# Will this change to a Trainium2 kernel pass its check?

The kernel runs 3 model parts in a row (vith, minicpm2, bitnet) on the 8 cores of one Trainium2 chip. It is written with Tile and Bass and kept as a source tree under src/, which a build step joins into one file. The check builds it, runs it in the instruction-level simulator with the race detector on, and compares the outputs with a reference. The source before the change passes.

## The change

~~~diff
--- a/src/bitnet/chain.py
+++ b/src/bitnet/chain.py
@@ -18,13 +18,12 @@
     mixT = yield from attn.attend(env, rings, qblk, s.kT, t["b_v"], pr, raw)
     mix = open_("b_mix", [Landing("b_mixall", [128, 8, QH * MY_B])])
     mix.gather(mixT[:].rearrange("p b h -> p (b h)"))
-    yield need("rows10")
-    x2 = entry.residual(env, s.rows10)
+    yield need("x2")
     env.done("b_attn")
     yield mix.arrived()
     every = open_("b_x1", [Landing("b_every", [128, 8, oproj.SEND], view=lambda ap: ap.bitcast(oproj.F32))])
     yield need("b_wo")
-    x1 = yield from oproj.project(env, rings, every, mix.tile, t["b_wo"], x2, cols["g_m"])
+    x1 = yield from oproj.project(env, rings, every, mix.tile, t["b_wo"], s.x2, cols["g_m"])
     env.done("b_x1")
     yield every.arrived()
     hid = open_("b_hid", [Landing("b_hidall", [HM, 8, KH * 96])])
--- a/src/common/env.py
+++ b/src/common/env.py
@@ -6,6 +6,7 @@
 AXIS = mybir.AxisListType
 RANKS = 8
 P = 128
+SETTLE = 20.0
 TABLES = {"natural_log_exp_and_others": ("ln", "exp"), "exp_and_others": ("exp", "tanh"), "gelu_apprx_tanh_and_others": ("gelu", "tanh")}
 FIRST = {"ln": "natural_log_exp_and_others", "exp": "exp_and_others", "tanh": "exp_and_others", "gelu": "gelu_apprx_tanh_and_others"}
 class Env:
@@ -31,6 +32,10 @@
         if engine == "act":
             return self.nc.scalar.activation(out, in_, ACT.Copy)
         return self.nc.vector.tensor_copy(out, in_)
+    def settle(self, *tiles):
+        if self.arena.rehearsal:
+            for t in tiles:
+                t[:]._touch(SETTLE)
     def tick(self, now, *step):
         self.now, self.step = now, step
         if self.arena.rehearsal:
--- a/src/common/exchange.py
+++ b/src/common/exchange.py
@@ -1,11 +1,10 @@
 from contextlib import ExitStack
 from dataclasses import dataclass, field
 from concourse import mybir
-from src.common.env import BF16, RANKS
+from src.common.env import BF16, RANKS, SETTLE
 from src.common.weave import Pause
 GROUP = [list(range(RANKS))]
 EARLY = 2
-SETTLE = 14.0
 FIRST = 4.5
 LINK = 0.17e6
 BEHIND = 2.0
--- a/src/common/output.py
+++ b/src/common/output.py
@@ -5,6 +5,7 @@
     for group, y in ys:
         at, own, first = 16 * (group.c0 - c0), 16 * group.n, 16 * group.c0
         for g in range(2):
+            env.settle(y)
             env.nc.scalar.dma_start(out=rows[at : at + own, g * half : (g + 1) * half], in_=y[64 * g + first : 64 * g + first + own, :])
     return rows
 def gather_rows(env, name, rows, chunks, width, pad=0):
--- a/src/common/stream.py
+++ b/src/common/stream.py
@@ -4,7 +4,7 @@
 SYNC = mybir.DependencyInfo(mybir.DependencyClass.Sync, mybir.DependencyReason.DATA)
 RATE = 0.2e6
 LATENCY = 2.0
-PACE = 2.1
+PACE = 2.0
 BYTES = 2
 def columns(tile, src, parts):
     n = src.shape[-1] // parts
--- a/src/minicpm2/entry.py
+++ b/src/minicpm2/entry.py
@@ -11,6 +11,7 @@
     return xs
 def keep_input(env, source, xs, y0):
     nc = env.nc
+    env.settle(y0)
     for x, g in zip(xs, GROUPS):
         chunks = [c for c in source.chunks if c in g.chunks]
         if chunks:
--- a/src/schedule.py
+++ b/src/schedule.py
@@ -1,6 +1,7 @@
 from types import SimpleNamespace
 from src.bitnet import cache as b_cache
 from src.bitnet import chain as b_chain
+from src.bitnet import entry as b_entry
 from src.bitnet import loads as b_loads
 from src.bitnet.config import KI as B_KI
 from src.bitnet.config import SAME as B_SAME
@@ -101,9 +102,11 @@
     store_rows(env, rows0, env.outs[0], ALL, V_HALF, 4)
     rows = unfold(env, "rows_y10", [(G0, s.y1["0"])], 768)
     yield need("sent b_new")
-    s.rows10 = yield from gather_rows(env, "rows_y10", rows, 1, 1536, pad=256)
-    env.done("rows10")
-    store_rows(env, s.rows10, env.outs[1], G0, 768)
+    rows10 = yield from gather_rows(env, "rows_y10", rows, 1, 1536, pad=256)
+    yield wait(1.0)
+    s.x2 = b_entry.residual(env, rows10)
+    env.done("x2")
+    store_rows(env, rows10, env.outs[1], G0, 768)
 def outputs1(env, s):
     yield need("y1.1")
     rows = unfold(env, "rows_y11", [(G1, s.y1["1"])], 768)
@@ -116,7 +119,7 @@
     yield need("tables")
     for name, same, ki in (("m", M_SAME, M_KI), ("b", B_SAME, B_KI)):
         yield need(f"{name}_wqkv")
-        yield wait(10.0)
+        yield wait(18.0 if name == "m" else 10.0)
         if name == "m":
             m_loads.twin(env, s.tiles["m_wqkv"])
         yield from merge(env, s.tiles[f"{name}_wqkv"], s.cols[name]["g_a"], same, ki)
~~~

## Review

The diff moves the residual that fills x2 from src/bitnet/chain.py into src/schedule.py, and adds env.settle, which touches tiles during a rehearsal. Where are settle-like touches, rehearsal, rows10, x2 and residual named in src/, and which files define them?

~~~text
$ grep -rnE '_touch|rehears|rows10|\bx2\b|residual|SETTLE|PACE' src
src/schedule.py:14:from src.common.rehearsal import Ghost, Rehearsal
src/schedule.py:37:        rehearsal, paths = Rehearsal(), Paths(first, by_length)
src/schedule.py:38:        env = Env(ghost, ghost, ins, outs, Arena(rehearsal), 0, paths)
src/schedule.py:40:        runs.append((env.now, rehearsal, paths))
src/schedule.py:41:    _, rehearsal, paths = min(runs, key=lambda run: run[0])
src/schedule.py:42:    sends = plan_sections(rehearsal, SECTIONS)
src/schedule.py:44:        print("MODEL", [(k, round(t, 1)) for k, (t, _), _ in rehearsal.sends], {k: round(v, 1) for k, v in rehearsal.events.items()})
src/schedule.py:45:        print("IDLE", round(sum(i[1] for i in rehearsal.idle), 1), [(round(t, 1), round(d, 1), who) for t, d, who in rehearsal.idle if d > 1.5])
src/schedule.py:49:            program(Env(tc, tc.nc, ins, outs, Arena(rehearsal, sbuf, psum, sends), pid, paths))
src/schedule.py:75:    env.ports = Ports(env, SECTIONS, env.arena.rehearsal)
src/schedule.py:104:    s.rows10 = yield from gather_rows(env, "rows_y10", rows, 1, 1536, pad=256)
src/schedule.py:105:    env.done("rows10")
src/schedule.py:106:    store_rows(env, s.rows10, env.outs[1], G0, 768)
src/common/arena.py:60:    def __init__(self, rehearsal, sbuf=None, psum=None, sends=()):
src/common/arena.py:62:        self.rehearsal = None if sbuf else rehearsal
src/common/arena.py:63:        self.offsets = place(rehearsal.tiles) if sbuf else None
src/common/arena.py:64:        self.banks = iter(deal(rehearsal.banks)) if sbuf else None
src/common/arena.py:65:        self.sends, self.landings = sends, rehearsal.landings
src/common/arena.py:68:        if self.rehearsal:
src/common/arena.py:69:            return self.rehearsal.tile(name, shape, dtype, slots)
src/common/arena.py:75:        if self.rehearsal:
src/common/arena.py:76:            return self.rehearsal.bank(shape)
src/common/stream.py:7:PACE = 2.1
src/common/stream.py:55:        while self.credit > PACE and (self.pieces or self.paced or self.stores) and not quiet:
src/common/stream.py:56:            self.credit -= PACE
src/common/weave.py:42:    def __init__(self, rehearsal, by_length):
src/common/weave.py:43:        self.left, self.send, self.moves, needed = {}, {}, rehearsal.moves, {}
src/common/weave.py:45:        for n, i, us, pause, need in reversed(rehearsal.steps):
src/common/weave.py:49:            made = rehearsal.made.get((n, i), ())
src/common/weave.py:53:    now, vector, clock, rehearsal = env.now, 0.0, Clock(), env.arena.rehearsal
src/common/weave.py:81:            if rehearsal:
src/common/weave.py:82:                rehearsal.idle.append((now, starts[name] - now, {n: round(starts[n] - now, 1) if n in starts else one[2] for n, one in left.items()}))
src/common/weave.py:94:        if rehearsal:
src/common/weave.py:95:            rehearsal.steps.append((name, index[name], max(cost, p.vec if p.heavy else 0.0), pause, p.need))
src/common/rehearsal.py:3:        self._touch, self.shape = touch, shape
src/common/rehearsal.py:6:            if isinstance(one, Ghost) and one._touch:
src/common/rehearsal.py:7:                one._touch()
src/common/rehearsal.py:8:        return Ghost(self._touch, self.shape)
src/common/rehearsal.py:12:        return Ghost(self._touch, self.shape)
src/common/env.py:36:        if self.arena.rehearsal:
(67 lines in all)
~~~

The grep printed 40 of 67 lines: Ghost stores _touch in src/common/rehearsal.py lines 3 to 8, src/common/arena.py line 63 calls place(rehearsal.tiles), and the settle definition in the diff passes an argument to _touch. How does the Ghost's touch treat an argument, and how are a tile's life and the banks recorded?

~~~text
$ cat -n src/common/rehearsal.py | sed -n '1,75p'
1	class Ghost:
2	    def __init__(self, touch=None, shape=None):
3	        self._touch, self.shape = touch, shape
4	    def _next(self, *args, **named):
5	        for one in (self, *args, *named.values()):
6	            if isinstance(one, Ghost) and one._touch:
7	                one._touch()
8	        return Ghost(self._touch, self.shape)
9	    def __getattr__(self, name):
10	        if name.startswith("__"):
11	            raise AttributeError(name)
12	        return Ghost(self._touch, self.shape)
13	    __call__ = __getitem__ = __add__ = __radd__ = _next
14	    def __enter__(self):
15	        return self
16	    def __exit__(self, *_):
17	        return False
18	    def __iter__(self):
19	        return iter((self,))
20	class Rehearsal:
21	    def __init__(self):
22	        self.time, self.position, self.tiles, self.turns = 0.0, 0, [], {}
23	        self.sends, self.landings, self.events, self.idle = [], {}, {}, []
24	        self.steps, self.made, self.moves = [], {}, {}
25	        self.banks = []
26	    @property
27	    def now(self):
28	        return self.time, self.position
29	    def tile(self, name, shape, dtype, slots):
30	        self.position += 1
31	        self.turns[name] = turn = self.turns.get(name, -1) + 1
32	        note = {"name": name, "slot": turn % slots, "slots": slots, "shape": list(shape), "dtype": dtype, "first": self.now, "last": self.now}
33	        self.tiles.append(note)
34	        def touch(longer=0.0):
35	            self.position += 1
36	            note["last"] = max(note["last"], (self.time + longer, self.position))
37	        return Ghost(touch, list(shape))
38	    def bank(self, shape):
39	        self.position += 1
40	        life = [self.position, self.position]
41	        self.banks.append(life)
42	        def touch():
43	            self.position += 1
44	            life[1] = self.position
45	        return Ghost(touch, list(shape))
~~~

Lines 34 to 36 answer it: touch moves a tile's last to the current time plus longer; a bank's touch (lines 42 to 44) takes no argument and holds only positions. Two hazards follow: bytes shared too early for x2, rows_y10 or y, and a bank handed to settle. How does place in src/common/arena.py turn these lives into shared bytes?

~~~text
$ cat -n src/common/arena.py | sed -n '1,80p'
1	from random import Random
2	from concourse import mybir
3	from src.common.env import BF16, F32
4	CAPACITY = 212800
5	ALIGN = 32
6	START = 20.0
7	BANK, BANKS = 2048, 8
8	def size_of(note):
9	    n = mybir.dt.size(note["dtype"])
10	    for d in note["shape"][1:]:
11	        n *= d
12	    return -(-n // ALIGN) * ALIGN
13	def items_of(notes):
14	    items = {}
15	    for n in notes:
16	        key, size = (n["name"], n["slot"]), size_of(n)
17	        old = items.get(key, (0, n["first"], n["last"]))
18	        items[key] = (max(size, old[0]), min(n["first"], old[1]), max(n["last"], old[2], (START, 0)))
19	    return [(k, *v) for k, v in items.items()]
20	def place(notes, tries=400):
21	    items = items_of(notes)
22	    span = max(i[3] for i in items)[0]
23	    best = None
24	    for n in range(tries):
25	        rng = Random(n)
26	        life, noise = (n % 8) / 4, 0.0 if n < 8 else 0.6
27	        weight = lambda i: i[1] * (1 + life * (i[3][0] - i[2][0]) / span) * (1 + noise * rng.random())
28	        offsets, failed = place_in_order(sorted(items, key=lambda i: (-weight(i), i[0])))
29	        if not failed:
30	            return offsets
31	        best = failed if best is None or failed[1] < best[1] else best
32	    key, size, first, last = best
33	    raise AssertionError(f"arena: no room for {key} ({size} bytes, {first}..{last}): {crowd(items, first, last)}")
34	def place_in_order(items):
35	    done, offsets = [], {}
36	    for key, size, first, last in items:
37	        at = 0
38	        for start, end, f, l in sorted(done):
39	            if f <= last and first <= l and start < at + size and at < end:
40	                at = end
41	        if at + size > CAPACITY:
42	            return None, (key, size, first, last)
43	        done.append((at, at + size, first, last))
44	        offsets[key] = at
45	    return offsets, None
46	def crowd(items, first, last):
47	    moments = sorted({i[2] for i in items if first <= i[2] <= last} | {first})
48	    total, when = max((sum(i[1] for i in items if i[2] <= t <= i[3]), t) for t in moments)
49	    alive = sorted(((i[1], i[0][0]) for i in items if i[2] <= when <= i[3]), reverse=True)
50	    return f"{total} bytes at {when}: {alive[:24]}"
51	def deal(lives):
52	    until, banks = [-1] * BANKS, []
53	    for first, last in lives:
54	        bank = min(range(BANKS), key=lambda b: until[b])
55	        assert until[bank] < first, f"all PSUM banks are taken at {first}: {until}"
56	        until[bank] = last
57	        banks.append(bank)
58	    return banks
59	class Arena:
60	    def __init__(self, rehearsal, sbuf=None, psum=None, sends=()):
61	        self.sbuf, self.psum = sbuf, psum
62	        self.rehearsal = None if sbuf else rehearsal
63	        self.offsets = place(rehearsal.tiles) if sbuf else None
64	        self.banks = iter(deal(rehearsal.banks)) if sbuf else None
65	        self.sends, self.landings = sends, rehearsal.landings
66	        self.turns = {}
67	    def tile(self, name, shape, dtype=BF16, slots=1):
68	        if self.rehearsal:
69	            return self.rehearsal.tile(name, shape, dtype, slots)
70	        turn = self.turns[name] = self.turns.get(name, -1) + 1
71	        return self.sbuf.tile(shape, dtype, name=name, tag=f"{name}_{turn}", offset=self.offsets[name, turn % slots])
72	    def small(self, width=1, dtype=F32):
73	        return self.tile("small", [128, width], dtype, slots=48)
74	    def bank(self, use, shape, dtype=F32):
75	        if self.rehearsal:
76	            return self.rehearsal.bank(shape)
77	        turn = self.turns[use] = self.turns.get(use, -1) + 1
78	        return self.psum.tile(shape, dtype, name=f"ps_{use}", tag=f"ps_{use}_{turn}", offset=next(self.banks) * BANK)
~~~

place (lines 20 to 45) may give two items the same bytes if their recorded lives do not meet, and items_of lines 14 to 19 join the lives of one slot. SETTLE moves from src/common/exchange.py to env.py with a new value. What does the exchange use it for?

~~~text
$ cat -n src/common/exchange.py | sed -n '1,80p'
1	from contextlib import ExitStack
2	from dataclasses import dataclass, field
3	from concourse import mybir
4	from src.common.env import BF16, RANKS
5	from src.common.weave import Pause
6	GROUP = [list(range(RANKS))]
7	EARLY = 2
8	SETTLE = 14.0
9	FIRST = 4.5
10	LINK = 0.17e6
11	BEHIND = 2.0
12	LANES = 4
13	LANE = 3.0
14	@dataclass
15	class Landing:
16	    name: str
17	    shape: list
18	    dtype: object = BF16
19	    dram: bool = False
20	    view: object = None
21	    def make(self, env):
22	        if self.dram:
23	            return env.nc.dram_tensor(self.name, self.shape, self.dtype, addr_space="Shared")
24	        return env.arena.tile(self.name, self.shape, self.dtype)
25	    @property
26	    def bytes(self):
27	        n = mybir.dt.size(self.dtype)
28	        for d in self.shape:
29	            n *= d
30	        return n // 2 if self.dram else n
31	    def written(self, tile):
32	        whole = tile[tuple(slice(None) for _ in self.shape)]
33	        return self.view(whole) if self.view else whole
34	@dataclass
35	class Move:
36	    out: object
37	    src: object
38	    repeat: str = None
39	    rearrange: str = None
40	    sizes: dict = None
41	@dataclass
42	class Port:
43	    key: str
44	    landings: list
45	    ports: object = None
46	    tiles: list = field(default_factory=list)
47	    sem: object = None
48	    cc: object = None
49	    arrives: float = 0.0
50	    @property
51	    def tile(self):
52	        return self.tiles[0]
53	    def send(self, moves):
54	        self.ports.send(self, moves)
55	    def arrived(self, rank=0):
56	        return Pause(until=self.arrives, bulk=rank)
57	    def gather(self, src):
58	        out = self.landings[0].written(self.tile)
59	        self.send([Move(out, src, repeat="R p f -> S p R f")])
60	class Ports:
61	    def __init__(self, env, sizes, rehearsal=None):
62	        self.env, self.sizes, self.rehearsal = env, sizes, rehearsal
63	        self.known, self.sent, self.section, self.stack = {}, 0, -1, ExitStack()
64	        self.ends = [0.0] * LANES
65	        self.entries = {sum(sizes[: i + 1]) for i in range(len(sizes))}
66	        if rehearsal is None:
67	            self.order = env.arena.sends
68	            self.enter()
69	    def open(self, key, landings):
70	        if self.rehearsal:
71	            port = self.known[key] = Port(key, landings, self)
72	            port.first = self.rehearsal.now
73	            port.tiles = [l.make(self.env) for l in landings]
74	            port.notes = self.rehearsal.tiles[-sum(not l.dram for l in landings) :] if any(not l.dram for l in landings) else []
75	            self.rehearsal.landings[key] = landings
76	            return port
77	        return self.known.setdefault(key, Port(key, landings, self))
78	    def free(self, moves):
79	        return self.ends[min(moves, LANES) - 1 - LANES] + LANE
80	    def flight(self, moves, size):
~~~

How do the lines from 80 on open a landing, mark its send and wait for arrival?

~~~text
$ cat -n src/common/exchange.py | sed -n '80,150p'
80	    def flight(self, moves, size):
81	        for _ in range(moves):
82	            self.ends.append(max(self.ends[-1], self.free(1), self.env.now) + size / moves / LINK)
83	    def enter(self):
84	        self.section += 1
85	        start = sum(self.sizes[: self.section])
86	        keys = self.order[start : start + self.sizes[self.section]] if self.section < len(self.sizes) else []
87	        if not keys:
88	            return
89	        outs = []
90	        for key in keys:
91	            port = self.known.setdefault(key, Port(key, self.env.arena.landings[key], self))
92	            port.tiles = [l.make(self.env) for l in port.landings]
93	            outs += [l.written(t) for l, t in zip(port.landings, port.tiles)]
94	        cc = self.stack.enter_context(self.env.tc.collective(replica_groups=GROUP, shared_outs=outs, sems=len(keys), stream=f"s{self.section % 2}"))
95	        for key, sem in zip(keys, cc.sems):
96	            self.known[key].sem, self.known[key].cc = sem, cc
97	    def send(self, port, moves):
98	        self.sent += 1
99	        size = sum(l.bytes for l in port.landings)
100	        self.flight(len(moves), size)
101	        port.arrives = self.ends[-1] + FIRST + (0.0 if self.env.step[0] == "a" else BEHIND)
102	        if self.sent + EARLY in self.entries:
103	            self.flight(1, 0)
104	        self.env.done(f"sent {port.key}")
105	        if self.rehearsal:
106	            self.rehearsal.sends.append((port.key, self.rehearsal.now, port.notes))
107	            self.rehearsal.moves[self.env.step] = len(moves)
108	            for m in moves:
109	                m.out(m.src)
110	                m.src._touch(SETTLE)
111	            return
112	        assert self.order[self.sent - 1] == port.key, (self.order[self.sent - 1], port.key)
113	        total = 0
114	        for m in moves:
115	            total += port.cc.remote_dma_broadcast_einops(m.out, m.src, remote_sem=port.sem, repeat=m.repeat, rearrange=m.rearrange, sizes=m.sizes)
116	        if self.env.step[0] == "a":
117	            self.env.stream.sends = [port.cc.last_trigger]
118	        port.cc.wait_inc(port.sem, total, acquire=[l.written(t) for l, t in zip(port.landings, port.tiles)])
119	        if self.sent == sum(self.sizes[: self.section + 1]) - EARLY:
120	            self.stack.close()
121	            self.enter()
122	def plan_sections(rehearsal, sizes):
123	    assert sum(sizes) == len(rehearsal.sends), f"{len(rehearsal.sends)} sends: {[k for k, _, _ in rehearsal.sends]}"
124	    start, entry = 0, (0.0, 0)
125	    for n in sizes:
126	        for _, _, notes in rehearsal.sends[start : start + n]:
127	            for note in notes:
128	                note["first"] = min(note["first"], entry)
129	        start += n
130	        entry = rehearsal.sends[start - 1 - EARLY][1]
131	    return [k for k, _, _ in rehearsal.sends]
132	def partial(out, src):
133	    return Move(out, src, rearrange="R (S i) f -> S (R i) f")
134	def rows_in_dram(out, src):
135	    return Move(out, src, repeat="R (c i) f -> S c R i f", sizes={"i": 16})
~~~

Ports.send line 110 lengthens the recorded life of each move's source by SETTLE, plan_sections lines 122 to 131 moves landings' first back to the entry of their section, and line 94 passes them as shared_outs. The diff adds src/bitnet/entry.py's residual to src/schedule.py. What tiles, banks and engines does residual use, with which source?

~~~text
$ cat -n src/bitnet/entry.py | sed -n '1,70p'
1	from concourse import bass
2	from src.common import scaled
3	from src.common.env import ALU, F32, P
4	from src.common.exchange import Landing, Move
5	from src.common.norms import square_sum
6	from src.common.own import folds, turn_own, wide
7	from src.common.weave import wait
8	from src.bitnet.config import D, KI, MY_D
9	HALF = 768
10	WIDTH = 2 * HALF
11	def landing():
12	    return Landing("b_hT", [P, 8, 16 * (KI + 2)], view=lambda ap: ap.bitcast(F32))
13	def norm_gather(env, rings, port, y1, gain):
14	    nc, tile = env.nc, env.arena.tile
15	    pt = turn_own(env, rings["t"], y1, HALF)
16	    stats = [env.arena.small() for _ in range(2)]
17	    square_sum(env, y1[:, 256:HALF], stats[0][:], tile("b_junk", [P, HALF])[:, 256:HALF], count=env.consts.twice[:])
18	    square_sum(env, y1[:, 0:256], stats[1][:], tile("b_h0", [P, 256])[:], "dve", D / 2)
19	    home = tile("b_h0own", [P, 16, KI + 2])
20	    nc.gpsimd.memset(home[64:128, :, KI : KI + 2].bitcast(F32), 0.0)
21	    mine = home[:].rearrange("p o k -> p k o")
22	    own = pt[:].rearrange("p b (g o) -> p g b o", g=2)[:, :, :, 0:16]
23	    nc.vector.tensor_tensor(mine[:, 0:KI, :].rearrange("p (g b) o -> p g b o", g=2), own, wide(folds(gain), [P, 2, KI // 2, 16]), ALU.mult)
24	    yield wait(0.3)
25	    rs = env.arena.small()
26	    scaled.row_scale(env, [st[:] for st in stats], rs[0:64])
27	    nc.vector.tensor_scalar(home[0:64, :, KI : KI + 2].bitcast(F32).rearrange("p o k -> p (o k)"), env.consts.fold[0:64, 0:16], rs[0:64], None, ALU.mult)
28	    port.send([Move(port.tile[:].bitcast(F32), home[:].rearrange("p o k -> p (o k)").bitcast(F32), repeat="R p f -> S p R f")])
29	def by_token(hT):
30	    return hT[:].rearrange("p r (o k) -> p (r o) k", k=KI + 2)
31	def scale(env, ring, hT):
32	    out, ps = env.arena.small(), env.arena.bank(ring, [P, 1])
33	    rs = by_token(hT)[0:16, :, KI : KI + 2].bitcast(F32).rearrange("p t k -> p (t k)")
34	    env.nc.tensor.matmul(ps[:], lhsT=rs, rhs=env.consts.ones[0:16, 0:1], start=True, stop=True)
35	    env.nc.vector.tensor_copy(out[:], ps[:])
36	    return out
37	def residual(env, rows):
38	    mine = env.arena.tile("b_x2", [96, MY_D])
39	    for at, n in ((0, 256), (256, 64)):
40	        env.nc.gpsimd.dma_start(out=mine[:, at : at + n], in_=rows[0:96, bass.ds((env.pid * MY_D + at) % WIDTH, n)])
41	    return mine
~~~

In src/common/exchange.py Ports.send calls wait_inc for each port, and Ports.enter opens a collective for each section. The hunk at line 104 of src/schedule.py replaces rows10 by x2. In what order do sends and stores stand around it?

~~~text
$ cat -n src/schedule.py | sed -n '26,105p'
26	from src.vith.config import A, B
27	from src.vith.config import HALF as V_HALF
28	X = {"mm": "x.mm", "s": "x.s", "t": "x.t"}
29	SHOW = False
30	ALL = Group("all", 0, 4)
31	SECTIONS = [4, 4, 4, 4, 4, 3, 3, 3]
32	Y = {"mm": "y.mm", "s": "y.s", "t": "y.t"}
33	def emit(tc, ins, outs):
34	    ghost, first, runs = Ghost(), Rehearsal(), []
35	    program(Env(ghost, ghost, ins, outs, Arena(first), 0))
36	    for by_length in (False, True):
37	        rehearsal, paths = Rehearsal(), Paths(first, by_length)
38	        env = Env(ghost, ghost, ins, outs, Arena(rehearsal), 0, paths)
39	        program(env)
40	        runs.append((env.now, rehearsal, paths))
41	    _, rehearsal, paths = min(runs, key=lambda run: run[0])
42	    sends = plan_sections(rehearsal, SECTIONS)
43	    if SHOW:
44	        print("MODEL", [(k, round(t, 1)) for k, (t, _), _ in rehearsal.sends], {k: round(v, 1) for k, v in rehearsal.events.items()})
45	        print("IDLE", round(sum(i[1] for i in rehearsal.idle), 1), [(round(t, 1), round(d, 1), who) for t, d, who in rehearsal.idle if d > 1.5])
46	    with tc.sbuf_pool(name="arena", bufs=1) as sbuf, tc.psum_pool(name="banks", bufs=1) as psum:
47	        pid = tc.nc.gpsimd.partition_id()
48	        with tc.manual_schedule():
49	            program(Env(tc, tc.nc, ins, outs, Arena(rehearsal, sbuf, psum, sends), pid, paths))
50	def loads(env, s, names):
51	    for name in names:
52	        s.tiles[name] = env.stream.load(name)
53	def program(env):
54	    s = SimpleNamespace(tiles={}, y0={}, y1={})
55	    env.stream = Stream(env)
56	    v_loads.add(env)
57	    m_loads.add(env)
58	    b_loads.add(env)
59	    env.consts = Consts(env)
60	    s.vecs = (Vectors(env, "early", env.nc.scalar), Vectors(env, "late", env.nc.sync))
61	    s.cols = {"v": v_loads.early_vectors(env, s.vecs[0])}
62	    s.vecs[0].load()
63	    env.act_table("ln")
64	    env.consts.more(env)
65	    loads(env, s, ["v_x0", "v_x1", "v_wk", "v_wq", "v_x2", "v_x3", "v_wv", "v_wo"])
66	    s.tiles["v_xown"] = v_loads.own_rows(env)
67	    s.cols["v"].update(v_loads.vectors(env, s.vecs[1]))
68	    s.cols.update(m=m_loads.vectors(env, s.vecs[1]), b=b_loads.vectors(env, s.vecs[1]))
69	    s.vecs[1].load()
70	    s.tables = Tables()
71	    s.tables.load(env, s)
72	    loads(env, s, ["v_rows", "v_wup", "v_wdown"])
73	    paced = ["b_kn", "m_wqkv", "m_wo", "m_wgate", "m_wup", "m_wdown", "b_wqkv", "b_v", "b_wo", "b_wgate", "b_wup", "b_wd"]
74	    env.stream.pace(s.tiles, paced, after="v_qkv")
75	    env.ports = Ports(env, SECTIONS, env.arena.rehearsal)
76	    streams = [("a", express(env, s)), ("b", back(env, s)), ("c", middle(env, s)), ("out", outputs(env, s)), ("out1", outputs1(env, s))]
77	    streams += [(f"out{part.name}", last_outputs(env, s, part)) for part in LAST["2"]]
78	    weave(env, streams + [("merged", merged(env, s)), ("cache", cache(env, s))])
79	    env.stream.flush()
80	def express(env, s):
81	    yield from v_chain.prologue(env, s)
82	    yield from v_chain.chain(env, s, A, X)
83	    yield from m_chain.inputs(env, s, A, X)
84	    yield from m_chain.rest(env, s, G0, X)
85	    yield from b_chain.chain(env, s, X)
86	def back(env, s):
87	    yield need("v_qkv")
88	    yield from v_chain.chain(env, s, B, Y)
89	    yield from m_chain.inputs(env, s, B, Y)
90	    yield need("qkvA")
91	    yield from m_chain.rest(env, s, G2, Y)
92	def middle(env, s):
93	    yield need("qkvA")
94	    yield from m_chain.rest(env, s, G1, X)
95	def outputs(env, s):
96	    yield need("y0B")
97	    yield need("sent m_part0")
98	    rows = unfold(env, "rows_y0", [(g, s.y0[g.name]) for g in (A, B)], V_HALF)
99	    yield need("sent b_in")
100	    rows0 = yield from gather_rows(env, "rows_y0", rows, 4, 2 * V_HALF)
101	    store_rows(env, rows0, env.outs[0], ALL, V_HALF, 4)
102	    rows = unfold(env, "rows_y10", [(G0, s.y1["0"])], 768)
103	    yield need("sent b_new")
104	    s.rows10 = yield from gather_rows(env, "rows_y10", rows, 1, 1536, pad=256)
105	    env.done("rows10")
~~~

The lines showed residual at src/bitnet/entry.py 37 to 41 writing b_x2 through nc.gpsimd, and rows_y10 gathered after the wait for "sent b_new". The hazards: a gpsimd or collective order that blocks, bytes of b_x2, y0 or y reused too early, room in the arena, a changed weave order, a bank in settle. What do gather_rows, unfold and store_rows do?

~~~text
$ grep -rnE . src/common/output.py
1:from src.common.exchange import Landing, Move, rows_in_dram
2:def unfold(env, name, ys, half):
3:    c0 = ys[0][0].c0
4:    rows = env.arena.tile(f"{name}_own", [16 * sum(g.n for g, _ in ys), 2 * half])
5:    for group, y in ys:
6:        at, own, first = 16 * (group.c0 - c0), 16 * group.n, 16 * group.c0
7:        for g in range(2):
8:            env.nc.scalar.dma_start(out=rows[at : at + own, g * half : (g + 1) * half], in_=y[64 * g + first : 64 * g + first + own, :])
9:    return rows
10:def gather_rows(env, name, rows, chunks, width, pad=0):
11:    port = env.ports.open(name, [Landing(name, [128 * chunks, width + pad], dram=True)])
12:    port.send([rows_in_dram(port.tile[:, 0:width].rearrange("(c r i) f -> c r i f", r=8, i=16), rows[:])])
13:    yield port.arrived()
14:    return port.tile
15:def store_rows(env, buf, out, group, half, parts=2):
16:    n = group.width // parts
17:    env.stream.later([(out[128 * group.c0 + n * i : 128 * group.c0 + n * (i + 1), :], buf[n * i : n * (i + 1), 0 : 2 * half]) for i in range(parts)])
18:def last_rows(env, name, y, group, half, out, dram):
19:    first = 16 * group.c0
20:    port = env.ports.open(name, [Landing(name, [128, 2 * half], dram=dram)])
21:    port.send([
22:        Move(port.tile[:, g * half : (g + 1) * half], y[64 * g + first : 64 * g + first + 16, :], repeat="R i f -> S (R i) f")
23:        for g in range(2)])
24:    yield port.arrived()
25:    env.nc.sync.dma_start(out=out[group.tokens, :], in_=port.tile[:, :])
~~~

Lines 10 to 14 of src/common/output.py show that rows_y10 is a DRAM landing, and line 8 reads y through the scalar queue, so y is a DMA source. Which names wait for rows10 or x2, which callers hand y0 to keep_input, and who fills the y1 and y0 tiles that settle receives?

~~~text
$ grep -rnE 'rows10|"x2"|b_x2|keep_input|y0 = |y1 = |s\.y[01]\[|settle|class Pause|def tick|def done|def need|def wait' src
src/minicpm2/chain.py:8:    y0, own = s.y0[source.name], 16 * source.n
src/minicpm2/chain.py:11:    entry.keep_input(env, source, s.mx, y0)
src/minicpm2/chain.py:40:        s.y1[part.name] = yield from ffn.finish(env, part, rings["mm"], tiles, x1, deep)
src/minicpm2/entry.py:12:def keep_input(env, source, xs, y0):
src/schedule.py:98:    rows = unfold(env, "rows_y0", [(g, s.y0[g.name]) for g in (A, B)], V_HALF)
src/schedule.py:102:    rows = unfold(env, "rows_y10", [(G0, s.y1["0"])], 768)
src/schedule.py:104:    s.rows10 = yield from gather_rows(env, "rows_y10", rows, 1, 1536, pad=256)
src/schedule.py:105:    env.done("rows10")
src/schedule.py:106:    store_rows(env, s.rows10, env.outs[1], G0, 768)
src/schedule.py:109:    rows = unfold(env, "rows_y11", [(G1, s.y1["1"])], 768)
src/schedule.py:114:    yield from last_rows(env, f"rows_y{part.name}", s.y1[part.name], part, 768, env.outs[1], dram=part is not LAST["2"][-1])
src/common/stream.py:51:    def tick(self, cost, quiet):
src/common/weave.py:12:class Pause:
src/common/weave.py:22:def wait(us, rank=0):
src/common/weave.py:31:def need(event):
src/common/env.py:34:    def tick(self, now, *step):
src/common/env.py:42:    def done(self, event, at=0.0):
src/vith/chain.py:57:    s.y0[g.name] = yield from ffn.finish(env, g, rings["mm"], got.tiles, base2)
src/build.py:175:    def needs(a, b, seen):  # whether loading a needs b loaded first
src/bitnet/chain.py:8:    yield from entry.norm_gather(env, rings, ah, s.y1["0"], cols["rest"])
src/bitnet/chain.py:21:    yield need("rows10")
src/bitnet/chain.py:22:    x2 = entry.residual(env, s.rows10)
src/bitnet/entry.py:38:    mine = env.arena.tile("b_x2", [96, MY_D])
~~~

The printed lines of src/common/exchange.py show wait_inc and shared_outs, and lines 119 to 121 close one section and enter the next, but they do not show who waits on the semaphore. Where in the library are collective, wait_inc, shared_outs and the reuse of an overlapping offset defined?

~~~text
$ grep -rnE 'def (collective|wait_inc|remote_dma_broadcast_einops|manual_schedule|__exit__|__enter__|_?release\w*|_?acquire\w*)|shared_outs|overlap' lib/concourse
(library or docs, not printed)
~~~

In src/, chain.py line 21 is the one need of rows10 (the diff replaces it), and y0 and y1 come from ffn.finish (src/vith/chain.py 57, src/minicpm2/chain.py 40). Are finish's results SBUF tiles, or banks that settle cannot touch?

~~~text
$ grep -rnE 'def finish|return y|return out|arena\.tile\(f?"(y|m_y|v_y|b_x|\{)|y0|, y = | y = ' src
src/minicpm2/chain.py:8:    y0, own = s.y0[source.name], 16 * source.n
src/minicpm2/chain.py:10:    yield from entry.norm_gather(env, source, rings, port, y0, s.cols["m"]["rest"])
src/minicpm2/chain.py:11:    entry.keep_input(env, source, s.mx, y0)
src/minicpm2/ffn.py:29:def finish(env, group, ring, gots, x1, deep):
src/minicpm2/ffn.py:30:    y = env.arena.tile(f"m_y{group.name}", [P, HALF])
src/minicpm2/ffn.py:33:    return y
src/minicpm2/entry.py:12:def keep_input(env, source, xs, y0):
src/minicpm2/entry.py:19:            nc.sync.dma_start(out=x[lo, 0:FROM], in_=y0[lo, :])
src/minicpm2/entry.py:20:            nc.sync.dma_start(out=x[lo, FROM:HALF], in_=y0[hi, 0 : HALF - FROM])
src/minicpm2/entry.py:21:            nc.sync.dma_start(out=x[hi, 0:512], in_=y0[hi, HALF - FROM : FROM])
src/minicpm2/entry.py:22:            nc.sync.dma_start(out=x[hi, 512:HALF], in_=y0[lo, 0:256])
src/minicpm2/entry.py:23:def norm_gather(env, source, rings, port, y0, gain):
src/minicpm2/entry.py:30:    square_sum(env, y0[:], stats[:, 0:1], junk[:, 0:FROM], count=D)
src/minicpm2/entry.py:31:    square_sum(env, y0[0:64, 0:256], stats[0:64, 1:2], tile("m_junk", [P, HALF], slots=2)[0:64, 0:256], "dve", D)
src/minicpm2/entry.py:32:    view = turned(turn_own(env, rings["t"], y0, FROM), source)
src/schedule.py:54:    s = SimpleNamespace(tiles={}, y0={}, y1={})
src/schedule.py:96:    yield need("y0B")
src/schedule.py:98:    rows = unfold(env, "rows_y0", [(g, s.y0[g.name]) for g in (A, B)], V_HALF)
src/schedule.py:100:    rows0 = yield from gather_rows(env, "rows_y0", rows, 4, 2 * V_HALF)
src/common/partials.py:7:        part = env.arena.tile(f"{name}_part{group.name}", [P, width], slots=group.n)
src/common/scaled.py:30:    return out
src/common/output.py:4:    rows = env.arena.tile(f"{name}_own", [16 * sum(g.n for g, _ in ys), 2 * half])
src/common/merge.py:14:    return out[:]
src/common/vectors.py:5:        self.rows = env.arena.tile(f"{name}_rows", [P, P])
src/common/vectors.py:6:        self.cols = env.arena.tile(f"{name}_cols", [P, P], F32)
src/common/own.py:16:    return out
src/common/norms.py:11:    return out
src/common/norms.py:17:    return out
src/vith/chain.py:57:    s.y0[g.name] = yield from ffn.finish(env, g, rings["mm"], got.tiles, base2)
src/vith/chain.py:58:    env.done(f"y0{g.name}")
src/vith/ffn.py:15:def finish(env, group, ring, gots, base):
src/vith/ffn.py:16:    y = env.arena.tile("v_y0", [P, HALF], slots=2)
src/vith/ffn.py:19:    return y
src/build.py:40:    return out
src/bitnet/ffn.py:33:    y = env.arena.tile("b_y2", [TOKENS, MY_D])
src/bitnet/ffn.py:35:    return y
src/bitnet/entry.py:36:    return out
src/bitnet/entry.py:38:    mine = env.arena.tile("b_x2", [96, MY_D])
~~~

The lib grep did not show who waits on a section's semaphores, so that stays open. PACE from the diff is used at src/common/stream.py lines 55 and 56, and store_rows calls env.stream.later. Which queue issues loads and stores there, how does PACE move them, and which manual dependency orders them against sends?

~~~text
$ cat -n src/common/stream.py | sed -n '1,80p'
1	from concourse import mybir
2	from src.common.env import BF16
3	RING = 12
4	SYNC = mybir.DependencyInfo(mybir.DependencyClass.Sync, mybir.DependencyReason.DATA)
5	RATE = 0.2e6
6	LATENCY = 2.0
7	PACE = 2.1
8	BYTES = 2
9	def columns(tile, src, parts):
10	    n = src.shape[-1] // parts
11	    last = (slice(None),) * (len(src.shape) - 1)
12	    return [(tile[(*last, slice(i * n, (i + 1) * n))], src[(*last, slice(i * n, (i + 1) * n))]) for i in range(parts)]
13	def chunks(tile, src, parts):
14	    n = src.shape[1] // parts
15	    return [(tile[:, i * n : (i + 1) * n, :], src[:, i * n : (i + 1) * n, :]) for i in range(parts)]
16	class Stream:
17	    def __init__(self, env):
18	        self.env = env
19	        self.sems = [env.tc.alloc_semaphore(f"stream{i}") for i in range(RING)]
20	        self.turn = 0
21	        self.free = 0.0
22	        self.sends = []
23	        self.loads = {}
24	    def add(self, name, shape, pieces, item=None, slots=1, before=None):
25	        self.loads[name] = (item or name, shape, pieces, slots, before)
26	    def load(self, *names):
27	        env = self.env
28	        tiles = []
29	        for name in names:
30	            item, shape, pieces, slots, before = self.loads.pop(name)
31	            tile = env.arena.tile(item, shape, BF16, slots)
32	            if before:
33	                before(tile)
34	            sem = self.sems[self.turn % RING]
35	            self.turn += 1
36	            moves = pieces(tile)
37	            with env.tc.tile_critical(name=f"load_{name}", done={(sem, 16 * len(moves)): [tile[:]]}):
38	                for dst, src in moves:
39	                    env.nc.sync.dma_start(out=dst, in_=src).then_inc(sem, 16)
40	            tiles.append(tile)
41	            size = BYTES
42	            for n in shape:
43	                size *= n
44	            self.free = max(self.free, env.now) + size / RATE
45	            env.done(name, self.free + LATENCY)
46	        return tiles if len(names) > 1 else tiles[0]
47	    def pace(self, tiles, names, after):
48	        self.after = after
49	        self.paced = [(tiles, name) for name in names]
50	        self.pieces, self.stores, self.credit = [], [], 0.0
51	    def tick(self, cost, quiet):
52	        if self.after not in self.env.events or self.env.last_matmul is None:
53	            return False
54	        self.credit += cost
55	        while self.credit > PACE and (self.pieces or self.paced or self.stores) and not quiet:
56	            self.credit -= PACE
57	            self.issue()
58	        return bool(self.pieces or self.paced or self.stores)
59	    def issue(self):
60	        if not self.pieces and not self.paced:
61	            self.pieces = [(None, *m) for m in self.stores.pop(0)]
62	        elif not self.pieces:
63	            tiles, name = self.paced.pop(0)
64	            item, shape, pieces, slots, _ = self.loads.pop(name)
65	            tiles[name] = self.env.arena.tile(item, shape, BF16, slots)
66	            self.pieces = [(name, *m) for m in pieces(tiles[name])]
67	        name, dst, src = self.pieces.pop(0)
68	        move = self.env.nc.sync.dma_start(out=dst, in_=src)
69	        for one in (self.env.last_matmul, *self.sends):
70	            self.env.tc.add_manual_dep(move.ins, one.ins.name, SYNC, reason="paced")
71	        self.sends = []
72	        if name and not self.pieces:
73	            self.env.done(name, self.env.now + LATENCY + 3.0)
74	    def later(self, moves):
75	        self.stores.append(moves)
76	    def flush(self):
77	        while self.pieces or self.paced or self.stores:
78	            self.issue()
~~~

Both callers pass SBUF tiles: v_y0 (src/vith/ffn.py 16) and m_y (src/minicpm2/ffn.py 30). Stream.issue puts paced loads and stores on nc.sync, with added dependencies on last_matmul and pending sends. Room in the arena and the library's semaphore waits stay open. Does the check accept the changed kernel?

## Verdict

1. The change moves residual's two nc.gpsimd loads of b_x2 from chain to outputs, lengthens source lives, lowers PACE and delays the m merge.
2. Read of rows_y10: src/common/output.py 12 to 14 still sends before residual reads, and src/common/exchange.py 118 gives the landing to wait_inc as acquire; wait(1.0) adds modelled time only. The chain's need of x2 replaces the one need of rows10 in the grep.
3. Bytes of b_x2: src/common/rehearsal.py 29 to 37 record its earlier first and its later reads, and src/common/arena.py 34 to 45 give separate offsets to lives that meet, so no live neighbour shares them in the plan.
4. settle: touch takes longer for tiles but not for banks; v_y0 and m_y are arena tiles, so the call is valid. It extends lives and shortens none.
5. Queue order: rows_y10's send precedes residual in the program on each core, so a gpsimd wait likely closes no cycle. PACE moves sync loads earlier, with the dependencies of src/common/stream.py lines 69 and 70 kept.
6. Open: place may find no room within 212800 bytes after longer lives, though it makes 400 tries; the section semaphores' clearing in the library was not seen; the changed weave might order a section differently. The room weighs most; likely it still fits.

Forecast: passes.

## The check

~~~text
tile_stack_vith_minicpm2_bitnet.py: 49 modules, 1862 lines
Relative error of output 0 in the simulator: 3.750e-03
Relative error of output 1 in the simulator: 4.204e-03
Relative error of output 2 in the simulator: 7.093e-03
1 passed
~~~

## What the pass rests on

The changed kernel passed, with relative errors from 3.750e-03 to 7.093e-03, so the arena found room. residual now reads rows_y10 soon after its send, and src/common/exchange.py line 117 names that landing in acquire. Where does lib/concourse/tile.py define wait_inc?

~~~text
$ grep -rnE 'def wait_inc|acquire' lib/concourse/tile.py
(library or docs, not printed)
~~~

The grep in lib/concourse/tile.py pointed to lines 727 to 801 for wait_inc, with acquire defaulting to an empty tuple. What does its docstring say of later accesses to acquired buffers, and does its code refuse a call without any?

~~~text
$ cat -n lib/concourse/tile.py | sed -n '727,804p'
(library or docs, not printed)
~~~

By the docstring of wait_inc, when a core lists in acquire a buffer that its peers wrote, whatever that core reads from or writes to the buffer after the call is held until the announced data has come in; the docstring names some other instructions that are held too. Whether an empty list would do here is left open, so a part of rows_y10 stays acquired. Is the acquire of its rows 0 to 95 what makes the moved residual safe?

The moved residual reads rows 0 to 95 of the Shared DRAM landing rows_y10 one modelled microsecond after its expected arrival, and store_rows reads the same landing. Port.arrived and wait(1.0) are only positions in the weave. The acquire of line 117 in src/common/exchange.py makes these reads wait for the peers' writes. With only rows 96 to 127 acquired, nothing orders the peers' writes of rows 0 to 95 before residual's gpsimd DMA, so the race detector should report a race, or the read should find unwritten bytes.

~~~diff
--- a/src/common/exchange.py
+++ b/src/common/exchange.py
@@ -114,7 +114,7 @@
             total += port.cc.remote_dma_broadcast_einops(m.out, m.src, remote_sem=port.sem, repeat=m.repeat, rearrange=m.rearrange, sizes=m.sizes)
         if self.env.step[0] == "a":
             self.env.stream.sends = [port.cc.last_trigger]
-        port.cc.wait_inc(port.sem, total, acquire=[l.written(t) for l, t in zip(port.landings, port.tiles)])
+        port.cc.wait_inc(port.sem, total, acquire=[t[96:128, :] if port.key == "rows_y10" else l.written(t) for l, t in zip(port.landings, port.tiles)])
         if self.sent == sum(self.sizes[: self.section + 1]) - EARLY:
             self.stack.close()
             self.enter()
~~~

A data race: the race detector likely reports RaceCondition between a peer's remote write of rows_y10 and a DMA read of it; an uninitialized read is the lesser possibility.

~~~text
tile_stack_vith_minicpm2_bitnet.py: 49 modules, 1862 lines
E   concourse.bass_interp.WorkerRaceCondition: Worker process crashed during simulation: 1 (exit code 1), 2 (exit code 1), 3 (exit code 1), 4 (exit code 1), 5 (exit code 1), 6 (exit code 1), 8 (exit code 1)
E   Worker 1 raised bass_rust.RaceCondition: Multi-core race on rows_y10: prior op issued by core 2, current op issued by core 0 (detected on core 0)
E   READ(rows_y10) without proper synchronization with prior op WRITE(rows_y10) that updates collective_2_88 to 36, but this READ only waited on collective_2_88 >= 32. The current op is SDMA packets on SWDGE queue 0 (qPoolDynamic) engines 0,1,2,3,4,5,6,7,8,9,10,11,12,13,14,15 (#8 on engine 0).
E   Prior Instruction I-2434 :  PL RemoteDMABroadcastHostgenTriggerAnt wait:S[DMAHW1_88]>=208 out=[dt.bfloat16@rows_y10_set:[[1, 1], [1, 229120]]] in=[dt.bfloat16@rows_y10_own_2431_set:[[1536, 16], [1, 1536]]] contiguous_bytes=3072 remote_sem=117 remote_sem_name=collective_2_88 local_sem_update=SyncUpdate(sync_type='semaphore', id=145, ant_name='DMAHOSTGEN2_88', update_mode='sem-add-imm', update_value=16, update_reg=None) src_stride_d=0 src_stride_i=262144 src_stride_j=0 dst_stride_s=57344 dst_stride_i=3584 dst_stride_j=0 dim_i=16 dim_j=1 dst_shared=True cce=0 cce_dtype=0 replica_group_size=8 port_peer_only=False  layer=timed_kernel
E   Current Instruction I-2610 :  PL DMACopy wait:S[DMASW0_88]>=16 out=[dt.bfloat16@b_x2_2609_set:[[320, 96], [1, 256]], R64[Pool_bcreg0_lo:Pool_bcreg0_hi]] in=[dt.bfloat16@rows_y10_set:R[Pool_tmp_5452][[1792, 96], [1, 256]], R64[Pool_bcreg0_lo:Pool_bcreg0_hi]] queue=qPoolDynamic mode=Copy oob_is_err=True cce_op=AluOpType.bypass single_packet=False ant_dge_precooked=False  update:S[DMASW0_88]+=16 layer=timed_kernel
E   Prior WRITE AP: PhysicalAccessPattern(ap=[[1792, 16], [1, 1536]], offset=57344, dtype=dt.bfloat16, dynamic_ap_info=None, memref='rows_y10', memsetref='rows_y10_set', shape_register=None, bass_ap=None)
E   Current READ AP: PhysicalAccessPattern(ap=[[1792, 96], [1, 256]], offset=0, dtype=dt.bfloat16, dynamic_ap_info=None, memref='rows_y10', memsetref='rows_y10_set', shape_register=None, bass_ap=None)
E   Shadow view of prior WRITE:1861
E   Shadow view of current READ:2023
E   Prior Instruction Traceback:
E     File "test_sim_stack_vith_minicpm2_bitnet.py", line 1161, in test_tile_stack_vith_minicpm2_bitnet
E       _rtest()
E     File "test_sim_stack_vith_minicpm2_bitnet.py", line 867, in test_tile_stack_vith_minicpm2_bitnet
E       _ret = tile_stack_vith_minicpm2_bitnet_kernel(tc, ins, outs)
E     File "src/main.py:8, in tile_stack_vith_minicpm2_bitnet_kernel
E       schedule__emit(tc, ins, outs)
E     File "src/schedule.py:50, in schedule__emit
E       schedule__program(common_env__Env(tc, tc.nc, ins, outs, common_arena__Arena(rehearsal, sbuf, psum, sends), pid, paths))
E     File "src/schedule.py:79, in schedule__program
E       common_weave__weave(env, streams + [("merged", schedule__merged(env, s)), ("cache", schedule__cache(env, s))])
E     File "src/common/weave.py:89, in common_weave__weave
E       p = next(left[name][0])
E     File "src/schedule.py:105, in schedule__outputs
E       rows10 = yield from common_output__gather_rows(env, "rows_y10", rows, 1, 1536, pad=256)
E     File "src/common/output.py:13, in common_output__gather_rows
E       port.send([common_exchange__rows_in_dram(port.tile[:, 0:width].rearrange("(c r i) f -> c r i f", r=8, i=16), rows[:])])
E     File "src/common/exchange.py:53, in send
E       self.ports.send(self, moves)
E     File "src/common/exchange.py:114, in send
E       total += port.cc.remote_dma_broadcast_einops(m.out, m.src, remote_sem=port.sem, repeat=m.repeat, rearrange=m.rearrange, sizes=m.sizes)
E     File "concourse/tile.py", line 989, in remote_dma_broadcast_einops
E     File "concourse/bass.py", line 830, in remote_dma_broadcast_einops
E   Current Instruction Traceback:
E     File "test_sim_stack_vith_minicpm2_bitnet.py", line 1161, in test_tile_stack_vith_minicpm2_bitnet
E       _rtest()
E     File "test_sim_stack_vith_minicpm2_bitnet.py", line 867, in test_tile_stack_vith_minicpm2_bitnet
E       _ret = tile_stack_vith_minicpm2_bitnet_kernel(tc, ins, outs)
E     File "src/main.py:8, in tile_stack_vith_minicpm2_bitnet_kernel
...
E     File "src/bitnet/entry.py:40, in bitnet_entry__residual
E       env.nc.gpsimd.dma_start(out=mine[:, at : at + n], in_=rows[0:96, bitnet_entry__bass.ds((env.pid * bitnet_config__MY_D + at) % bitnet_entry__WIDTH, n)])
E   caused by RuntimeError: in instruction I-2610: OpDebugInfo(OpDebugInfoData { op_name: None, tensorizer_id: None, filename: Some("tile_stack_vith_minicpm2_bitnet.py"), lineno: Some(1084), bass_funcname: Some("bitnet_entry__residual"), kernel_name: Some("test_tile_stack_vith_minicpm2_bitnet:timed_kernel"), 
E   (The other workers' errors are in this exception's `raised`, and on stderr.)
1 failed
~~~

## Why

The moved residual in src/bitnet/entry.py copies from rows 0 to 95 of rows_y10 into b_x2 by gpsimd DMAs, and the acquire that Ports.send in src/common/exchange.py passes to wait_inc orders those reads behind the peers' writes. The try that acquired rows 96 to 127 alone bears this out: RaceCondition named core 2's write, which updates collective_2_88 to 36, and core 0's read at residual, which had waited only for 32. The runs do not isolate what SETTLE, PACE, the m merge's wait or the arena's placement contribute. To carry away: the source before the change and the version that passed both acquire the whole rows_y10 landing, and narrowing that acquire left the moved residual's read racing a peer's write, although port.arrived and wait(1.0) stood before it.

Read before the verdict: src/common/rehearsal.py:1-75, src/common/arena.py:1-80, src/common/exchange.py:1-80, src/common/exchange.py:80-150, src/bitnet/entry.py:1-70, src/schedule.py:26-105, src/common/stream.py:1-80.
